# Will this change to a Trainium2 kernel pass its check?

The kernel runs 3 model parts in a row (wavlm, owsm, tinymoe) on the 8 cores of one Trainium2 chip. It is written with Tile and Bass and kept as a source tree under src/, which a build step joins into one file. The check builds it, runs it in the instruction-level simulator with the race detector on, and compares the outputs with a reference. The source before the change passes.

## The change

~~~diff
--- a/src/common/attend.py
+++ b/src/common/attend.py
@@ -16,7 +16,7 @@
         self.p = [ctx.new(f"{name}_p{i}") for i in range(3)]
         self.pt = [ctx.new(f"{name}_pt{i}") for i in range(3)]
         self.soft = ctx.new(f"{name}_soft")
-        self.flags = Flags(ctx.tc, f"{name}_attend", "scored maximum exp turned dve act mixed inverse dve_out act_out " + more)
+        self.flags = Flags(ctx.tc, f"{name}_attend", "scored maximum exp turned dve act mixed inverse dve_out act_out v_in values " + more)
         self.inputs, self.out, self.copied, self.written = inputs, out, {}, {}
     def col(self, c, i):
         at = c * len(self.work) + i
@@ -37,6 +37,8 @@
         self.copied[i] = flags.set(side, flags.hold(affine(self.nc, side, pt[:], ps[:]), turned))
     def mix(self, i):
         flags, w, pt, o = self.flags, self.work[i], self.pt[i % 3], self.o[i % len(self.o)]
+        if i == 0:
+            flags.wait(self.nc.tensor, ("values", flags.counts["values"]))
         flags.wait(self.nc.tensor, self.copied[i])
         if i >= len(self.o):
             flags.wait(self.nc.tensor, self.written[i - len(self.o)])
--- a/src/owsm/attention.py
+++ b/src/owsm/attention.py
@@ -12,14 +12,16 @@
         accumulate(nc, ps[:], [(w[:, i, k, :], h[:, k, :]) for k in range(KT)])
     nc.vector.tensor_scalar(ctx.new("o_qt")[:], qps[:], b[:, B_Q : B_Q + 1], SCALE, ALU.add, ALU.mult)
     affine(nc, "act", ctx.new("o_kt")[:], kps[:], bias=b[:, B_K : B_K + 1])
-def values(ctx):
-    nc, h, w, v = ctx.nc, ctx["o_h"], ctx["o_wqkv"], ctx.new("o_v")
-    banks = ctx.arena.banks(3, 4, 5)
-    nc.gpsimd.memset(v[:], 1.0)
+    nc.gpsimd.memset(ctx.new("o_v")[:], 1.0)
+def values(work):
+    ctx, nc, flags, h, w, v = work.ctx, work.nc, work.flags, work.ctx["o_h"], work.ctx["o_wqkv"], work.ctx["o_v"]
+    ps = work.spare[0]
     for t in range(TT):
-        ps = banks.take((128, 128), F32, "v")
-        accumulate(nc, ps[:], [(h[:, k, 128 * t : 128 * (t + 1)], w[:, 2, k, :]) for k in range(KT)])
-        affine(nc, "act" if t % 2 else "dve", v[:, t, :, 0:HEAD], ps[:].rearrange("p (h e) -> p h e", e=HEAD))
+        mm = accumulate(nc, ps[:, 128 * t : 128 * (t + 1)], [(h[:, k, 128 * t : 128 * (t + 1)], w[:, 2, k, :]) for k in range(KT)])
+    out = affine(nc, "act", v[:, :, :, 0:HEAD], ps[:].rearrange("p (t h e) -> p t h e", t=TT, e=HEAD))
+    flags.set("values", flags.hold(out, flags.set("v_in", mm)))
+    flags.finish("v_in", h, w)
+    flags.finish("values", v)
 def tiles(ctx):
     mix, rel, v = ctx.new("o_mix"), ctx["o_rel"], ctx["o_v"]
     for h in range(HEADS):
--- a/src/owsm/plan.py
+++ b/src/owsm/plan.py
@@ -5,7 +5,7 @@
     load = "w_out"
     return [
         Buf("o_win", (128, KT, 2 * HALF), BF16, load, "o_local"),
-        Buf("o_wqkv", (128, 3, KT, 128), BF16, load, "o_qkv"),
+        Buf("o_wqkv", (128, 3, KT, 128), BF16, load, "o_attn"),
         Buf("o_wo", (128, 8, 128), BF16, load, "o_branch"),
         Buf("o_wout", (128, 8, 2, 128), BF16, load, "o_branch"),
         Buf("o_wmerge", (128, 2, DIM), BF16, load, "o_merge"),
@@ -33,7 +33,7 @@
         Buf("o_small", (128, 128), F32, "w_hand", "o_mid"),
         Buf("o_n", (64, DIM), BF16, "w_hand", "w_hand"),
         Buf("o_nr", (128, TT, DIM), BF16, "w_hand", "o_local"),
-        Buf("o_h", (128, KT, TOKENS), BF16, "o_local", "o_qkv"),
+        Buf("o_h", (128, KT, TOKENS), BF16, "o_local", "o_attn"),
         Buf("o_at", (128, 2, TOKENS), BF16, "o_local", "o_attn"),
         Buf("o_gate", (128, TT, HALF), F32, "o_local", "o_attn"),
         Buf("o_gs", (128, 6 * TT), F32, "o_local", "o_qkv"),
--- a/src/schedule.py
+++ b/src/schedule.py
@@ -36,7 +36,7 @@
     project.turn_x(ctx)
     consts.keep_warm(ctx, 7, 6)
     project.qkv(ctx)
-    w_attention.attend(ctx)
+    w_attention.attend(ctx, {half: [lambda w, half=half: project.values(w, half)] for half in range(2)})
     w_attention.scatter_mix(ctx)
     ctx.exchange.close()
     ctx.nc.scalar.preload_act_table(ACT.Gelu_apprx_tanh)
@@ -68,8 +68,7 @@
     local_in.product_half(ctx)
     o_attention.queries_keys(ctx)
     w_handover.send(ctx, 1)
-    o_attention.values(ctx)
-    o_attention.attend(ctx, {0: gate.statistics, 2: gate.normalise, 3: gate.turn,
+    o_attention.attend(ctx, {0: o_attention.values, 1: gate.statistics, 2: gate.normalise, 3: gate.turn,
                              4: lambda w: gate.convolve(w, 0), 5: lambda w: gate.convolve(w, 1)})
     gate.send(ctx, 0)
     gate.send(ctx, 1)
--- a/src/wavlm/attention.py
+++ b/src/wavlm/attention.py
@@ -11,9 +11,9 @@
             first = 128 * (TT - 1 - j)
             yield dict(q=q[rows, 128 * j : 128 * (j + 1)], k=k[rows, :], bias=rel[:, h, first : first + 512],
                        v=[v[:, r, h, :] for r in range(TT)], out=mix[:, j, cols])
-def attend(ctx):
+def attend(ctx, steps):
     inputs = [ctx[n] for n in ("w_q01", "w_k01", "w_q2", "w_k2", "w_rel", "w_v")]
-    Attention(ctx, "w", list(tiles(ctx)), inputs, ctx["w_mix"], ((0, 1, 2), (3, 4), (5, 6))).run()
+    Attention(ctx, "w", list(tiles(ctx)), inputs, ctx["w_mix"], ((0, 1, 2), (3, 4), (5, 6))).run(steps)
 def scatter_mix(ctx):
     flat = "p j f -> p (j f)"
     ctx.exchange.send(ctx["w_mixr"][:].rearrange(flat), ctx["w_mix"][:].rearrange(flat), SCATTER)
--- a/src/wavlm/plan.py
+++ b/src/wavlm/plan.py
@@ -5,11 +5,11 @@
 def bufs():
     return [
         *(Buf(f"w_in{i}", (128, TT // 2, DIM), BF16, "w_load", "w_load") for i in range(2)),
-        Buf("w_xt", (128, KT, BLOCK), BF16, "w_load", "w_qkv"),
+        Buf("w_xt", (128, KT, BLOCK), BF16, "w_load", "w_attn"),
         Buf("w_wq", (128, KT, SLICE), BF16, "w_load", "w_qkv"),
         Buf("w_wk", (128, KT, SLICE), BF16, "w_load", "w_qkv"),
-        Buf("w_wv", (128, KT, SLICE), BF16, "w_load", "w_qkv"),
-        Buf("w_bv", (128, SLICE), BF16, "w_load", "w_qkv"),
+        Buf("w_wv", (128, KT, SLICE), BF16, "w_load", "w_attn"),
+        Buf("w_bv", (128, SLICE), BF16, "w_load", "w_attn"),
         Buf("w_rows", (8, 128), BF16, "w_load", "w_qkv"),
         Buf("w_cols", (128, 8), F32, "w_load", "w_qkv"),
         Buf("w_bup", (128, HT), BF16, "w_load", "w_qkv"),
--- a/src/wavlm/project.py
+++ b/src/wavlm/project.py
@@ -36,11 +36,21 @@
                 nc.vector.tensor_scalar(ctx.new(name)[:], ps[:], bias, SCALE, ALU.add, ALU.mult)
             else:
                 affine(nc, "act", ctx.new(name)[:], ps[:], bias=bias)
-    v = ctx.new("w_v")
-    nc.gpsimd.memset(v[:], 1.0)
-    for j in range(TT):
-        ps = banks.take((128, SLICE), F32, "v")
-        accumulate(nc, ps[:], [(xt[:, k, 128 * j : 128 * (j + 1)], ctx["w_wv"][:, k, :]) for k in range(KT)])
-        by_head = "p (h e) -> p h e"
-        nc.vector.tensor_tensor(v[:, j, :, 0:HEAD], ps[:].rearrange(by_head, e=HEAD), ctx["w_bv"][:].rearrange(by_head, e=HEAD), ALU.add)
+    nc.gpsimd.memset(ctx.new("w_v")[:], 1.0)
+def values(work, half):
+    ctx, nc, flags, v, by_head = work.ctx, work.nc, work.flags, work.ctx["w_v"], "p (h e) -> p h e"
+    if half == 0:
+        work.v_bank = ctx.arena.bank(7, (128, 2, SLICE), F32, "v")
+    else:
+        flags.wait(nc.tensor, ("values", 2))
+    for i in range(2):
+        j = 2 * half + i
+        mm = accumulate(nc, work.v_bank[:, i, :], [(ctx["w_xt"][:, k, 128 * j : 128 * (j + 1)], ctx["w_wv"][:, k, :]) for k in range(KT)])
+    made = flags.set("v_in", mm)
+    for i in range(2):
+        src, bias = work.v_bank[:, i, :].rearrange(by_head, e=HEAD), ctx["w_bv"][:].rearrange(by_head, e=HEAD)
+        out = nc.vector.tensor_tensor(v[:, 2 * half + i, :, 0:HEAD], src, bias, ALU.add)
+        flags.set("values", flags.hold(out, made))
+    flags.finish("v_in", ctx["w_xt"], ctx["w_wv"])
+    flags.finish("values", v, work.v_bank, ctx["w_bv"])
 
~~~

## Review

The change moves both V products into the attention loop, guarded by new flags v_in and values. This read of the shared attention class is to find out how run, score and mix order the steps, which engine each flag sits on, and what the spare banks are.

~~~text
$ cat -n src/common/attend.py | sed -n '1,80p'
1	from src.common.ctx import BF16, F32
2	from src.common.matmul import accumulate, affine, transpose
3	from src.common.softmax import exp_rows, minus_max
4	from src.common.sync import Flags
5	TURN, MIX = 2, 3
6	SIDES = ("dve", "act")
7	class Attention:
8	    def __init__(self, ctx, name, tiles, inputs, out, banks, more=""):
9	        arena, self.ctx, self.nc, self.work = ctx.arena, ctx, ctx.nc, tiles
10	        self.keys = tiles[0]["k"].shape[-1]
11	        self.kt = self.keys // 128
12	        s, t, o = banks
13	        self.s = [arena.bank(b, (128, self.keys), F32, "s") for b in s]
14	        self.t = [arena.bank(b, (128, self.kt, 128), BF16, "pt") for b in t]
15	        self.o = [arena.bank(b, (128, 65), F32, "o") for b in o]
16	        self.p = [ctx.new(f"{name}_p{i}") for i in range(3)]
17	        self.pt = [ctx.new(f"{name}_pt{i}") for i in range(3)]
18	        self.soft = ctx.new(f"{name}_soft")
19	        self.flags = Flags(ctx.tc, f"{name}_attend", "scored maximum exp turned dve act mixed inverse dve_out act_out " + more)
20	        self.inputs, self.out, self.copied, self.written = inputs, out, {}, {}
21	    def col(self, c, i):
22	        at = c * len(self.work) + i
23	        return self.soft[:, at : at + 1]
24	    def scores(self, i):
25	        w, s, flags = self.work[i], self.s[i % len(self.s)], self.flags
26	        scored = flags.set("scored", accumulate(self.nc, s[:], [(self.ctx["flip"][:], w["bias"]), (w["q"], w["k"])]))
27	        flags.set("maximum", flags.hold(minus_max(self.nc, self.col(0, i), s[:]), scored))
28	    def exp(self, i):
29	        flags, p = self.flags, self.p[i % 3]
30	        flags.set("exp", flags.hold(exp_rows(self.nc, p[:], self.s[i % len(self.s)][:], self.col(0, i)), ("maximum", i + 1)))
31	    def turn(self, i):
32	        flags, p, ps, pt = self.flags, self.p[i % 3], self.t[i % 2], self.pt[i % 3]
33	        flags.wait(self.nc.tensor, ("exp", i + 1))
34	        for r in range(self.kt):
35	            last = transpose(self.nc, ps[:, r, :], p[:, 128 * r : 128 * (r + 1)], self.ctx["ident"][:])
36	        side, turned = SIDES[i % 2], flags.set("turned", last)
37	        self.copied[i] = flags.set(side, flags.hold(affine(self.nc, side, pt[:], ps[:]), turned))
38	    def mix(self, i):
39	        flags, w, pt, o = self.flags, self.work[i], self.pt[i % 3], self.o[i % len(self.o)]
40	        flags.wait(self.nc.tensor, self.copied[i])
41	        if i >= len(self.o):
42	            flags.wait(self.nc.tensor, self.written[i - len(self.o)])
43	        mixed = flags.set("mixed", accumulate(self.nc, o[:], [(pt[:, r, :], w["v"][r]) for r in range(self.kt)]))
44	        inverse = flags.set("inverse", flags.hold(self.nc.vector.reciprocal(self.col(1, i), o[:, 64:65]), mixed))
45	        side = SIDES[1 - i % 2]
46	        out = affine(self.nc, side, w["out"], o[:, 0:64], scale=self.col(1, i))
47	        self.written[i] = flags.set(f"{side}_out", flags.hold(out, inverse))
48	    def run(self, between=None):
49	        n, flags, done = len(self.work), self.flags, {}
50	        with self.ctx.tc.tile_critical(name="attend", done=done):
51	            for i in range(n + MIX):
52	                if i < n:
53	                    self.scores(i)
54	                if 0 <= i - TURN < n:
55	                    self.turn(i - TURN)
56	                if 0 <= i - MIX < n:
57	                    self.mix(i - MIX)
58	                if i < n:
59	                    self.exp(i)
60	                for more in (between or {}).get(i, ()):
61	                    more(self)
62	            flags.finish("scored", self.ctx["flip"], *self.inputs)
63	            flags.finish("exp", *self.s)
64	            flags.finish("turned", *self.p)
65	            flags.finish("mixed", self.ctx["ident"], *self.pt, *self.inputs)
66	            for side in SIDES:
67	                flags.finish(side, *self.t)
68	                flags.finish(f"{side}_out", self.out, self.soft, *self.o)
69	            flags.done(done)
~~~

Lines 48 to 69 put every step in one tile_critical block; the between steps follow exp(i), and mix(0) falls at i equal to 3. Where is the spare bank held, how is run called, and what do gate steps share with the new values step?

~~~text
$ cat -n src/owsm/attention.py | sed -n '1,70p'
1	from src.common.attend import MIX, Attention
2	from src.common.ctx import ALU, BF16, F32
3	from src.common.exchange import GATHER
4	from src.common.matmul import accumulate, affine, transpose
5	from src.owsm.config import HEAD, HEADS, KT, SCALE, TOKENS, TT
6	from src.owsm.constants import B_K, B_Q, B_V
7	def queries_keys(ctx):
8	    nc, h, w, b = ctx.nc, ctx["o_h"], ctx["o_wqkv"], ctx["o_bcols"]
9	    banks = ctx.arena.banks(1, 2)
10	    qps, kps = (banks.take((128, TOKENS), F32, n) for n in "qk")
11	    for i, ps in enumerate((qps, kps)):
12	        accumulate(nc, ps[:], [(w[:, i, k, :], h[:, k, :]) for k in range(KT)])
13	    nc.vector.tensor_scalar(ctx.new("o_qt")[:], qps[:], b[:, B_Q : B_Q + 1], SCALE, ALU.add, ALU.mult)
14	    affine(nc, "act", ctx.new("o_kt")[:], kps[:], bias=b[:, B_K : B_K + 1])
15	def values(ctx):
16	    nc, h, w, v = ctx.nc, ctx["o_h"], ctx["o_wqkv"], ctx.new("o_v")
17	    banks = ctx.arena.banks(3, 4, 5)
18	    nc.gpsimd.memset(v[:], 1.0)
19	    for t in range(TT):
20	        ps = banks.take((128, 128), F32, "v")
21	        accumulate(nc, ps[:], [(h[:, k, 128 * t : 128 * (t + 1)], w[:, 2, k, :]) for k in range(KT)])
22	        affine(nc, "act" if t % 2 else "dve", v[:, t, :, 0:HEAD], ps[:].rearrange("p (h e) -> p h e", e=HEAD))
23	def tiles(ctx):
24	    mix, rel, v = ctx.new("o_mix"), ctx["o_rel"], ctx["o_v"]
25	    for h in range(HEADS):
26	        rows = slice(HEAD * h, HEAD * (h + 1))
27	        for j in range(TT):
28	            first = 128 * (TT - 1 - j)
29	            yield dict(q=ctx["o_qt"][rows, 128 * j : 128 * (j + 1)], k=ctx["o_kt"][rows, :], bias=rel[:, h, first : first + TOKENS],
30	                       v=[v[:, r, h, :] for r in range(TT)], out=mix[:, j, rows])
31	def turned_view(bank):
32	    return bank[:].bitcast(BF16)[:, 0:TOKENS].rearrange("p (t x) -> p t x", t=TT)
33	def turn_head(work, h):
34	    ctx, nc, flags, rows = work.ctx, work.nc, work.flags, slice(HEAD * h, HEAD * (h + 1))
35	    mixt = ctx.new(f"o_mixt{h}")
36	    ps = turned_view(work.spare[h])
37	    flags.wait(nc.tensor, (f"product{h}", 1))
38	    for i in (TT * h + TT - 2, TT * h + TT - 1):
39	        flags.wait(nc.tensor, work.written[i])
40	    for j in range(TT):
41	        last = transpose(nc, ps[rows, j, :], ctx["o_mix"][:, j, rows], ctx["ident"][:])
42	    turned = flags.set("head", last)
43	    out = affine(nc, "dve", mixt[rows, :], ps[rows].rearrange("p j t -> p (j t)"), bias=ctx["o_bcols"][rows, B_V : B_V + 1])
44	    flags.set(f"head{h}", flags.hold(out, turned))
45	    flags.finish(f"head{h}", mixt, work.spare[h], ctx["o_bcols"])
46	    flags.finish("head", ctx["o_mix"], ctx["ident"])
47	def send_head(ctx, h):
48	    rows = slice(HEAD * h, HEAD * (h + 1))
49	    ctx.exchange.send(ctx["o_mixr"][rows], ctx[f"o_mixt{h}"][rows, :], GATHER)
50	def attend(ctx, gate_steps):
51	    ctx.new("o_stats")
52	    inputs = [ctx[n] for n in ("o_qt", "o_kt", "o_rel", "o_v")]
53	    work = Attention(ctx, "o", list(tiles(ctx)), inputs, ctx["o_mix"], ((0, 1, 2), (3, 4), (5,)),
54	                     "aggregated shifted root normalised gate_in dve_gate act_gate conv product0 product1 head head0 head1")
55	    work.spare = [ctx.arena.bank(b, (128, TOKENS), F32, "spare") for b in (6, 7)]
56	    between = {step: [f] for step, f in gate_steps.items()}
57	    for h in range(HEADS):
58	        between.setdefault(TT * (h + 1) - 1 + MIX, []).append(lambda w, h=h: turn_head(w, h))
59	    work.run(between)
~~~

The attention class runs all steps inside one critical block, with finish at lines 62 to 68 and done at line 69. How does Flags count, hold, wait and finish, and does the semaphore count carry from one attention to the next?

~~~text
$ cat -n src/common/sync.py | sed -n '1,80p'
1	class Flags:
2	    def __init__(self, tc, section, names):
3	        self.sems = {n: tc.alloc_semaphore(f"{section}_{n}") for n in names.split()}
4	        self.counts = dict.fromkeys(self.sems, 0)
5	        self.tiles = {n: [] for n in self.sems}
6	    def set(self, name, instruction):
7	        instruction.then_inc(self.sems[name], 1)
8	        self.counts[name] += 1
9	        return name, self.counts[name]
10	    def wait(self, engine, event):
11	        name, value = event
12	        engine.wait_ge(self.sems[name], value)
13	    def hold(self, instruction, event):
14	        name, value = event
15	        instruction.wait_op(self.sems[name], value, "sem-ge")
16	        return instruction
17	    def finish(self, name, *tiles):
18	        self.tiles[name] += [t[:] for t in tiles]
19	    def done(self, into):
20	        for name, sem in self.sems.items():
21	            if self.counts[name]:
22	                into[(sem, self.counts[name])] = self.tiles[name]
~~~

Flags counts the set calls, and done hands the final counts with tiles to the critical block, and turn_head reads work.spare from the banks 6 and 7. What runs ahead of each attention block in src/schedule.py?

~~~text
$ cat -n src/schedule.py | sed -n '1,80p'
1	from concourse import mybir
2	from src.common import consts
3	from src.common.ctx import ACT
4	from src.common.stream import Stream
5	from src.owsm import attention as o_attention
6	from src.owsm import branch, constants, gate, local_in, merge, mlp, norm_in, norm_mid
7	from src.owsm import handover as o_handover
8	from src.owsm import loads as o_loads
9	from src.owsm import plan as o_plan
10	from src.tinymoe import attention as t_attention
11	from src.tinymoe import cache, norm, output, qkv
12	from src.tinymoe import loads as t_loads
13	from src.tinymoe import plan as t_plan
14	from src.wavlm import attention as w_attention
15	from src.wavlm import ffn, mixout, project
16	from src.wavlm import handover as w_handover
17	from src.wavlm import loads as w_loads
18	from src.wavlm import plan as w_plan
19	STAGES = (
20	    "w_load w_qkv w_attn w_out w_up w_hand o_local o_qkv o_attn o_branch o_merge o_mid o_mup o_mdown"
21	    " t_norm t_qkv t_attn t_out"
22	).split()
23	ORDERED = {mybir.EngineType.PE, mybir.EngineType.DVE, mybir.EngineType.Activation, mybir.EngineType.Pool}
24	EARLY, LATE = "w_all1 o_nr o_gsr o_mixr o_aur".split(), "o_mgr o_n2r o_x2r o_first o_mdr w_all0 o_all t_partr".split()
25	def bufs():
26	    return [*consts.bufs("w_load", "t_out"), *w_plan.bufs(), *o_plan.bufs(), *t_plan.bufs()]
27	def wavlm(ctx, stream):
28	    w_handover.declare(ctx)
29	    o_handover.declare(ctx)
30	    ctx.exchange.open(["w_mixr"], 1)
31	    w_loads.first(ctx, stream)
32	    w_loads.second(ctx, stream)
33	    o_loads.vectors(ctx, stream)
34	    t_loads.vectors(ctx, stream)
35	    consts.keep_warm(ctx, 7, 12)
36	    project.turn_x(ctx)
37	    consts.keep_warm(ctx, 7, 6)
38	    project.qkv(ctx)
39	    w_attention.attend(ctx)
40	    w_attention.scatter_mix(ctx)
41	    ctx.exchange.close()
42	    ctx.nc.scalar.preload_act_table(ACT.Gelu_apprx_tanh)
43	    z = mixout.begin(ctx)
44	    sent = mixout.widen(ctx)
45	    constants.columns(ctx)
46	    w_loads.third(ctx, stream, sent)
47	    z, chunks = mixout.project(ctx, z)
48	    o_loads.weights(ctx, stream)
49	    consts.keep_warm(ctx, 7, 7)
50	    mixout.first_norm(ctx, z, chunks)
51	    mixout.residual(ctx)
52	    constants.diagonals(ctx)
53	    ffn.second_norm(ctx, 1, ffn.both(ctx, 1, (6, 7), (2, 3)))
54	def owsm(ctx, stream):
55	    ctx.exchange.open(EARLY, 9)
56	    gate.clear_pads(ctx)
57	    constants.own_rows(ctx)
58	    norm_in.normalise_own(ctx)
59	    products = constants.bias_products(ctx)
60	    feed = ffn.up(ctx, 0)
61	    constants.folded_sums(ctx, *products)
62	    constants.folded_gains(ctx)
63	    t_loads.tables(ctx)
64	    norm_in.turn(ctx)
65	    constants.folded_attention_gain(ctx)
66	    t_loads.cache(ctx, stream, "k", ctx.rows_arrived)
67	    local_in.gate(ctx)
68	    local_in.product_half(ctx)
69	    o_attention.queries_keys(ctx)
70	    w_handover.send(ctx, 1)
71	    o_attention.values(ctx)
72	    o_attention.attend(ctx, {0: gate.statistics, 2: gate.normalise, 3: gate.turn,
73	                             4: lambda w: gate.convolve(w, 0), 5: lambda w: gate.convolve(w, 1)})
74	    gate.send(ctx, 0)
75	    gate.send(ctx, 1)
76	    o_attention.send_head(ctx, 0)
77	    o_attention.send_head(ctx, 1)
78	    ctx.exchange.close()
79	    output.clear(ctx)
80	    ctx.exchange.open(LATE, 14, "late")
~~~

gate.statistics moves from step 0 to step 1. Which banks, flags and engines do the gate steps use, and on which buffers?

~~~text
$ cat -n src/owsm/gate.py | sed -n '1,52p'
1	from src.common.ctx import ALU, BF16, F32
2	from src.common.exchange import GATHER
3	from src.common.matmul import accumulate, affine, transpose
4	from src.owsm.config import EPS, HALF, PAD, TAPS, TOKENS, TT
5	def clear_pads(ctx):
6	    ctx.nc.gpsimd.memset(ctx.new("o_ut")[:], 0.0)
7	    ctx.nc.gpsimd.memset(ctx.new("o_pair")[:], 0.0)
8	def statistics(work):
9	    ctx, nc, flags, small = work.ctx, work.nc, work.flags, work.ctx["o_stats"]
10	    for t in range(TT):
11	        last = nc.vector.bn_aggr(small[:, 2 * t : 2 * t + 2], ctx["o_gsr"][:, :, 6 * t : 6 * t + 6])
12	    r, var = small[:, 8 : 8 + TT], small[:, 1 : 2 * TT : 2]
13	    shifted = nc.gpsimd.tensor_scalar(r, var, 1.0, EPS, ALU.mult, ALU.add)
14	    flags.hold(shifted, flags.set("aggregated", last))
15	    root = nc.gpsimd.tensor_tensor(r, r, ctx["minus_half"][:, 0:TT], ALU.pow)
16	    flags.set("root", flags.hold(root, flags.set("shifted", shifted)))
17	    flags.finish("aggregated", ctx["o_gsr"])
18	    flags.finish("root", ctx["minus_half"])
19	def normalise(work):
20	    ctx, nc, flags, small = work.ctx, work.nc, work.flags, work.ctx["o_stats"]
21	    gn = ctx.new("o_gn")
22	    for t in range(TT):
23	        out = nc.vector.tensor_scalar(gn[:, t, :], ctx["o_gate"][:, t, :], small[:, 2 * t : 2 * t + 1], small[:, 8 + t : 9 + t], ALU.subtract, ALU.mult)
24	        if t == 0:
25	            flags.hold(out, ("root", 1))
26	    flags.set("normalised", out)
27	    flags.finish("normalised", small, ctx["o_gate"])
28	def turn(work):
29	    ctx, nc, flags = work.ctx, work.nc, work.flags
30	    ut, chan = ctx["o_ut"], ctx["o_chan32"]
31	    flags.wait(nc.tensor, ("normalised", 1))
32	    for i, side in enumerate(("dve", "act")):
33	        ps = work.spare[i][:].bitcast(BF16)[:, 0:TOKENS].rearrange("p (t x) -> p t x", t=TT)
34	        for t in range(TT):
35	            last = transpose(nc, ps[:, t, :], ctx["o_gn"][:, t, i:HALF:2], ctx["ident"][:])
36	        turned = flags.set("gate_in", last)
37	        dst = ut[:, i, PAD : PAD + TOKENS].rearrange("p (t x) -> p t x", t=TT)
38	        out = affine(nc, side, dst, ps, chan[:, 0, i : i + 1], chan[:, 1, i : i + 1])
39	        flags.set(f"{side}_gate", flags.hold(out, turned))
40	        flags.finish(f"{side}_gate", chan, ut)
41	    flags.finish("gate_in", ctx["o_gn"], ctx["ident"])
42	def convolve(work, i):
43	    ctx, nc, flags = work.ctx, work.nc, work.flags
44	    ps, au = work.spare[i], ctx.new(f"o_au{i}")
45	    flags.wait(nc.tensor, (("dve_gate", "act_gate")[i], 1))
46	    taps = [(ctx["o_diag"][:, i, j, :], ctx["o_ut"][:, i, j : j + TOKENS]) for j in range(TAPS)]
47	    conv = flags.set("conv", accumulate(nc, ps[:], taps))
48	    flags.set(f"product{i}", flags.hold(nc.vector.tensor_tensor(au[:], ps[:], ctx["o_at"][:, i, :], ALU.mult), conv))
49	    flags.finish("conv", ctx["o_diag"], ctx["o_ut"])
50	    flags.finish(f"product{i}", au, ps, ctx["o_at"])
51	def send(ctx, i):
52	    ctx.exchange.send(ctx["o_aur"][:, i, :, :], ctx[f"o_au{i}"][:], GATHER)
~~~

The owsm V product writes several matmul groups into one bank before one read. How does accumulate set start and stop, and how does affine pick its instruction on ACT and DVE?

~~~text
$ cat -n src/common/matmul.py | sed -n '1,21p'
1	from src.common.ctx import ACT, ALU
2	def accumulate(nc, out, pairs, start=True, stop=True):
3	    last = len(pairs) - 1
4	    for i, (lhsT, rhs) in enumerate(pairs):
5	        done = nc.tensor.matmul(out, lhsT, rhs, start=start and i == 0, stop=stop and i == last)
6	    return done
7	def transpose(nc, out, in_, ident):
8	    return nc.tensor.transpose(out, in_, ident)
9	def affine(nc, engine, out, in_, scale=None, bias=None):
10	    tensor = nc.gpsimd if engine == "pool" else nc.vector
11	    if engine == "act":
12	        if scale is None and bias is None:
13	            return nc.scalar.copy(out, in_)
14	        return nc.scalar.activation(out, in_, ACT.Identity, bias=0.0 if bias is None else bias, scale=1.0 if scale is None else scale)
15	    if scale is None and bias is None:
16	        return tensor.tensor_copy(out, in_)
17	    if bias is None:
18	        return tensor.tensor_scalar(out, in_, scale, None, ALU.mult)
19	    if scale is None:
20	        return tensor.tensor_scalar(out, in_, bias, None, ALU.add)
21	    return tensor.tensor_scalar(out, in_, scale, bias, ALU.mult, ALU.add)
~~~

The matmul helpers were opened for start flags; keep_warm uses bank 7. Which tiles does project.qkv take from bank 7 before the new values step, and where does w_xt come from?

~~~text
$ cat -n src/wavlm/project.py | sed -n '1,45p'
1	from src.common.ctx import ALU, BF16, F32
2	from src.common.matmul import accumulate, affine, transpose
3	from src.wavlm.config import HEAD, HT, KT, SCALE, SLICE, TT
4	def turn_x(ctx):
5	    nc, x, xt = ctx.nc, [ctx[f"w_in{j // 2}"][:, j % 2, :] for j in range(TT)], ctx.new("w_xt")
6	    banks = ctx.arena.banks(0, 1, 2, 3)
7	    tiles = [banks.take((128, TT, 128), BF16, "xt") for k in range(4)]
8	    for half in (0, 2):
9	        for k in range(4):
10	            for j in range(half, half + 2):
11	                transpose(nc, tiles[k][:, j, :], x[j][:, k : KT * 128 : KT], ctx["ident"][:])
12	    for k in range(KT):
13	        if k < 4:
14	            ps = tiles[k]
15	        else:
16	            ps = banks.take((128, TT, 128), BF16, "xt")
17	            for j in range(TT):
18	                transpose(nc, ps[:, j, :], x[j][:, k : KT * 128 : KT], ctx["ident"][:])
19	        affine(nc, "act" if k % 2 else "dve", xt[:, k, :], ps[:].rearrange("p j t -> p (j t)"))
20	def qkv(ctx):
21	    nc, xt, cols = ctx.nc, ctx["w_xt"], ctx.w_cols
22	    banks = ctx.arena.banks(4, 5, 6, 7)
23	    ps = ctx.arena.bank(7, (128, cols.n), BF16, "cols")
24	    cols.turn(ps[:])
25	    cols.copy(ps[:])
26	    ps = ctx.arena.bank(6, (HT, 128), BF16, "bup")
27	    transpose(nc, ps[:], ctx["w_bup"][:], ctx["ident"][:])
28	    affine(nc, "act", ctx.new("w_bupt")[:], ps[:])
29	    for lo, hi, names in ((0, 128, ("w_q01", "w_k01")), (128, 192, ("w_q2", "w_k2"))):
30	        rows = slice(0, hi - lo)
31	        for name, w, b in zip(names, ("w_wq", "w_wk"), ("b_q", "b_k")):
32	            ps = banks.take((hi - lo, 512), F32, name)
33	            accumulate(nc, ps[:], [(ctx[w][:, k, lo:hi], xt[:, k, :]) for k in range(KT)])
34	            bias = cols.col(b, lo // 128, rows)
35	            if b == "b_q":
36	                nc.vector.tensor_scalar(ctx.new(name)[:], ps[:], bias, SCALE, ALU.add, ALU.mult)
37	            else:
38	                affine(nc, "act", ctx.new(name)[:], ps[:], bias=bias)
39	    v = ctx.new("w_v")
40	    nc.gpsimd.memset(v[:], 1.0)
41	    for j in range(TT):
42	        ps = banks.take((128, SLICE), F32, "v")
43	        accumulate(nc, ps[:], [(xt[:, k, 128 * j : 128 * (j + 1)], ctx["w_wv"][:, k, :]) for k in range(KT)])
44	        by_head = "p (h e) -> p h e"
45	        nc.vector.tensor_tensor(v[:, j, :, 0:HEAD], ps[:].rearrange(by_head, e=HEAD), ctx["w_bv"][:].rearrange(by_head, e=HEAD), ALU.add)
~~~

The old V loop took its bank from the list 4, 5, 6, 7 outside the critical block. What do the documents say of critical blocks, of their entry waits, and of tiles allocated inside one?

~~~text
$ grep -rnE critical docs
(library or docs, not printed)
~~~

The grep pointed to docs/trainium-docs/programming-models/02-tile.md lines 118 to 155 for sections with done. qkv shows bank 7 held cols and later took q and k banks 4 to 7. What does each engine wait for at entry with done, and how are memory users inside ordered with those outside?

~~~text
$ cat -n docs/trainium-docs/programming-models/02-tile.md | sed -n '114,175p'
(library or docs, not printed)
~~~

Page 02-tile.md says that with done= an instruction in the body is given waits on previous uses of its own tensors, and code behind the section that needs what the body did with a listed tile is given a wait on the value listed for it; it did not show tiles allocated in a section. V products of several groups now share a bank and one ACT copy reads four dimensions. What do the pages on PSUM say of the start flag, of groups in one bank, and of pending zeros?

~~~text
$ grep -rnE 'start=True|zero region|has_written|accumulation group' docs/trainium-docs
(library or docs, not printed)
~~~

Line 169 of 02-psum.md says that, for matmuls without skip_group_check=True, the simulator refuses a start=True where another group in that bank and quadrant has not been closed yet; each V group closes before the next opens. No line read shows a rule on PSUM tiles made inside a section. Does the changed kernel pass the check?

## Verdict

1. Both V products move into the attention section (attend.py 50). Before, Tile ordered them; now v_in and values do, while Tile still makes the body's writes of V wait for the memsets ahead of the section.
2. V before use: attend.py mix(0) falls at i=3, after the values steps (owsm 0, wavlm 0 and 1). It waits on PE for values 1 (owsm) or 4 (wavlm, two DVE adds per half); later mixes follow on PE.
3. Counts: v_in comes from PE; values comes from ACT in owsm and from DVE in wavlm, so a count has one incrementing engine.
4. Bank 7, wavlm: half 1 waits for values 2, both adds of half 0. The adds wait for v_in of earlier matmuls, so no cycle appears.
5. Spare bank 6, owsm: gate.turn writes it at step 3, after mix(0) waited for the ACT copy.
6. Groups in one bank run one after another, each closed by stop, so no two are open at once.
7. Statistics at step 1 still precedes normalise at step 2.
8. Memory: extended buffers end at the attention stage and are listed under v_in or values.
9. Open: a PSUM tile made inside a section; SBUF tiles such as o_gn already are. It weighs little, so a pass is likely.

Forecast: passes.

## The check

~~~text
tile_stack_wavlm_owsm_tinymoe.py: 47 modules, 1709 lines
Relative error of output 0 in the simulator: 3.132e-03
Relative error of output 1 in the simulator: 5.435e-03
Relative error of output 2 in the simulator: 6.024e-03
1 passed
~~~

## What the pass rests on

The run passed with one passed and errors near 3e-03 to 6e-03, so the verdict held; the reason is not shown. The wait on values 2 in wavlm guards the reused bank 7. What exact lines stand around it in src/wavlm/project.py now?

~~~text
$ cat -n src/wavlm/project.py | sed -n '36,58p'
36	                nc.vector.tensor_scalar(ctx.new(name)[:], ps[:], bias, SCALE, ALU.add, ALU.mult)
37	            else:
38	                affine(nc, "act", ctx.new(name)[:], ps[:], bias=bias)
39	    nc.gpsimd.memset(ctx.new("w_v")[:], 1.0)
40	def values(work, half):
41	    ctx, nc, flags, v, by_head = work.ctx, work.nc, work.flags, work.ctx["w_v"], "p (h e) -> p h e"
42	    if half == 0:
43	        work.v_bank = ctx.arena.bank(7, (128, 2, SLICE), F32, "v")
44	    else:
45	        flags.wait(nc.tensor, ("values", 2))
46	    for i in range(2):
47	        j = 2 * half + i
48	        mm = accumulate(nc, work.v_bank[:, i, :], [(ctx["w_xt"][:, k, 128 * j : 128 * (j + 1)], ctx["w_wv"][:, k, :]) for k in range(KT)])
49	    made = flags.set("v_in", mm)
50	    for i in range(2):
51	        src, bias = work.v_bank[:, i, :].rearrange(by_head, e=HEAD), ctx["w_bv"][:].rearrange(by_head, e=HEAD)
52	        out = nc.vector.tensor_tensor(v[:, 2 * half + i, :, 0:HEAD], src, bias, ALU.add)
53	        flags.set("values", flags.hold(out, made))
54	    flags.finish("v_in", ctx["w_xt"], ctx["w_wv"])
55	    flags.finish("values", v, work.v_bank, ctx["w_bv"])
~~~

Lines 42 to 45 show that half 1 reuses v_bank after the wait on values 2, and line 52 is the DVE read of half 0. The mix(0) wait may be covered by copied and exp counts. Does taking the line 45 wait away bring a race?

The PE wait at project.py line 45 keeps the half 1 matmuls (line 48) from overwriting work.v_bank in bank 7 until both DVE adds of half 0 (lines 52 and 53) have read it. Between the section's own instructions Tile adds no wait, and at step 1 PE meets just scores(1) before these matmuls, as turn(0) with its exp wait comes at i=2. Without the wait, PE can overwrite what DVE still has to read, so the race detector should report a write of the v bank against a DVE read.

~~~diff
--- a/src/wavlm/project.py
+++ b/src/wavlm/project.py
@@ -41,8 +41,6 @@
     ctx, nc, flags, v, by_head = work.ctx, work.nc, work.flags, work.ctx["w_v"], "p (h e) -> p h e"
     if half == 0:
         work.v_bank = ctx.arena.bank(7, (128, 2, SLICE), F32, "v")
-    else:
-        flags.wait(nc.tensor, ("values", 2))
     for i in range(2):
         j = 2 * half + i
         mm = accumulate(nc, work.v_bank[:, i, :], [(ctx["w_xt"][:, k, 128 * j : 128 * (j + 1)], ctx["w_wv"][:, k, :]) for k in range(KT)])
~~~

The build succeeds and the run fails with a RaceCondition between a PE matmul of line 48 and the DVE add of line 52 on the v bank.

~~~text
tile_stack_wavlm_owsm_tinymoe.py: 47 modules, 1707 lines
E   concourse.bass_interp.WorkerRaceCondition: Worker process crashed during simulation: 1 (exit code 1), 2 (exit code 1), 3 (exit code 1), 4 (exit code 1), 5 (exit code 1), 6 (exit code 1), 7 (exit code 1), 8 (exit code 1)
E   Worker 1 raised bass_rust.PsumBankConflict: PSUM bank conflict (core 0): PE WRITE(v_22_388) and the earlier DVE READ(v_22_388) both use PSUM bank 7, partitions 0-31, and nothing orders them: the earlier instruction is DVE instruction #22 and engine PE is only synchronized with DVE instructions through #19. Two engines may not access one 2048-byte PSUM bank within the same 32-partition quadrant at the same time, reads included and whether or not their bytes overlap (here partitions 0-127 on DVE and 0-127 on PE): the bank is one single-ported RAM per partition and the hardware does not arbitrate. On trn2 the NEFF runs to completion and NRT reports TRAINIUM_NC_ERROR_TYPE_PSUM_COLLISION (NRT_EXEC_COMPLETED_WITH_ERR, code 1004), a colliding read can return corrupted data and a colliding Activation or DVE write is mostly dropped; measured for every pairing of a PE write, an Activation read or write and a DVE read or write in one block, clean across quadrants and across banks. Order the two with a semaphore wait, or put them on different banks. (neuron-cc's scheduler fences such pairs, 
E   Prior Instruction I-401 : DVE TensorTensor wait:S[w_attend_v_in]>=1 out=[dt.bfloat16@w_v_365_set:[[780, 128], [65, 3], [1, 64]]] in=[dt.float32@v_22_388_set:[[384, 128], [1, 192]], dt.bfloat16@w_bv_176_set:[[192, 128], [1, 192]]] op=AluOpType.add  update:S[w_attend_values]++1 layer=timed_kernel
E   Current Instruction I-407 :  PE Matmult out=[dt.float32@v_22_388_set:[[384, 128], [1, 192]]] in=[dt.bfloat16@w_wv_175_set:[[1152, 128], [1, 192]], dt.bfloat16@w_xt_278_set+256:[[3072, 128], [1, 128]]] start_tensor_calc=True stop_tensor_calc=False tile_size=(128, 128) tile_position=(0, 0)  layer=timed_kernel
E   Prior READ AP: PhysicalAccessPattern(ap=[[384, 128], [1, 192]], offset=0, dtype=dt.float32, dynamic_ap_info=None, memref='v_22_388', memsetref='v_22_388_set', shape_register=None, bass_ap=None)
E   Current WRITE AP: PhysicalAccessPattern(ap=[[384, 128], [1, 192]], offset=0, dtype=dt.float32, dynamic_ap_info=None, memref='v_22_388', memsetref='v_22_388_set', shape_register=None, bass_ap=None)
E   Prior Instruction Traceback:
E     File "test_sim_stack_wavlm_owsm_tinymoe.py", line 1161, in test_tile_stack_wavlm_owsm_tinymoe
E       _rtest()
E     File "test_sim_stack_wavlm_owsm_tinymoe.py", line 867, in test_tile_stack_wavlm_owsm_tinymoe
E       _ret = tile_stack_wavlm_owsm_tinymoe_kernel(tc, ins, outs)
E     File "src/main.py:16, in tile_stack_wavlm_owsm_tinymoe_kernel
E       schedule__run(ctx)
E     File "src/schedule.py:123, in schedule__run
E       schedule__wavlm(ctx, stream)
E     File "src/schedule.py:39, in schedule__wavlm
E       wavlm_attention__attend(ctx, {half: [lambda w, half=half: wavlm_project__values(w, half)] for half in range(2)})
E     File "src/wavlm/attention.py:16, in wavlm_attention__attend
E       common_attend__Attention(ctx, "w", list(wavlm_attention__tiles(ctx)), inputs, ctx["w_mix"], ((0, 1, 2), (3, 4), (5, 6))).run(steps)
E     File "src/common/attend.py:63, in run
E       more(self)
E     File "src/schedule.py:39, in <lambda>
E       wavlm_attention__attend(ctx, {half: [lambda w, half=half: wavlm_project__values(w, half)] for half in range(2)})
E     File "src/wavlm/project.py:50, in wavlm_project__values
E       out = nc.vector.tensor_tensor(v[:, 2 * half + i, :, 0:wavlm_config__HEAD], src, bias, common_ctx__ALU.add)
E   Current Instruction Traceback:
E     File "test_sim_stack_wavlm_owsm_tinymoe.py", line 1161, in test_tile_stack_wavlm_owsm_tinymoe
E       _rtest()
E     File "test_sim_stack_wavlm_owsm_tinymoe.py", line 867, in test_tile_stack_wavlm_owsm_tinymoe
E       _ret = tile_stack_wavlm_owsm_tinymoe_kernel(tc, ins, outs)
E     File "src/main.py:16, in tile_stack_wavlm_owsm_tinymoe_kernel
E       schedule__run(ctx)
E     File "src/schedule.py:123, in schedule__run
E       schedule__wavlm(ctx, stream)
E     File "src/schedule.py:39, in schedule__wavlm
E       wavlm_attention__attend(ctx, {half: [lambda w, half=half: wavlm_project__values(w, half)] for half in range(2)})
E     File "src/wavlm/attention.py:16, in wavlm_attention__attend
E       common_attend__Attention(ctx, "w", list(wavlm_attention__tiles(ctx)), inputs, ctx["w_mix"], ((0, 1, 2), (3, 4), (5, 6))).run(steps)
E     File "src/common/attend.py:63, in run
E       more(self)
...
E       mm = common_matmul__accumulate(nc, work.v_bank[:, i, :], [(ctx["w_xt"][:, k, 128 * j : 128 * (j + 1)], ctx["w_wv"][:, k, :]) for k in range(wavlm_config__KT)])
E     File "src/common/matmul.py:5, in common_matmul__accumulate
E       done = nc.tensor.matmul(out, lhsT, rhs, start=start and i == 0, stop=stop and i == last)
E   (The other workers' errors are in this exception's `raised`, and on stderr.)
1 failed
~~~

## Why

In src/wavlm/project.py both halves of the V product use work.v_bank in bank 7. Before half 1, PE waits for count 2 of semaphore values, which the two DVE adds of half 0 raise. The changed kernel passed. Without that wait, worker 1 raised PsumBankConflict: PE wrote bank 7 with nothing ordering it after a half 0 DVE add's read. The runs do not isolate the wait on values in mix(0), the owsm values step or the buffer lifetimes.

In these runs, PE's refilling of a PSUM bank that another engine had read inside an attention section held where PE had first waited for a count raised at or behind the last read, and failed where the wait on values before half 1 was removed.

Read before the verdict: src/common/attend.py:1-80, src/owsm/attention.py:1-70, src/common/sync.py:1-80, src/schedule.py:1-80, src/owsm/gate.py:1-52, src/common/matmul.py:1-21, src/wavlm/project.py:1-45, docs/trainium-docs/programming-models/02-tile.md:114-175.
